# Will this change to a Trainium2 kernel pass its check?

The kernel runs 3 model parts in a row (internlm, longf, tinymoe) on the 8 cores of one Trainium2 chip. It is written with Tile and Bass and kept as a source tree under src/, which a build step joins into one file. The check builds it, runs it in the instruction-level simulator with the race detector on, and compares the outputs with a reference. The source before the change passes.

## The change

~~~diff
--- a/src/common/exchange.py
+++ b/src/common/exchange.py
@@ -3,7 +3,7 @@
 from src.common.types import CHIP
 class Exchange:
     def __init__(self, tc, handle, spare):
-        self.tc, self.handle, self.used, self.sent = tc, handle, spare, []
+        self.tc, self.handle, self.used = tc, handle, spare
     def _send(self, out, src, **pattern):
         sem = self.handle.sems[self.used]
         self.used += 1
@@ -12,10 +12,9 @@
     def to_first(self, wholes, pairs):
         sem = self.handle.sems[self.used]
         self.used += 1
-        self.sent.append((sem, first.send(self.tc, self.handle, sem, pairs), wholes))
-        return self.sent[-1]
-    def collect(self, store):
-        first.collect(self.tc, self.handle, self.sent, store)
+        return sem, first.send(self.tc, self.handle, sem, pairs), wholes
+    def collect(self, received, store):
+        first.collect(self.tc, self.handle, received, store)
     def gather(self, out, src, pattern, **sizes):
         self._send(out, src, repeat=pattern, sizes=sizes)
     def scatter(self, out, src, pattern, **sizes):
--- a/src/common/stream.py
+++ b/src/common/stream.py
@@ -8,7 +8,7 @@
     src: Any
     queue: str = "sync"
 class Stream:
-    def __init__(self, tc, marks, ring=48, soft=8):
+    def __init__(self, tc, marks, ring=16, soft=4):
         self.tc, self.nc, self.marks, self.count = tc, tc.nc, marks, 0
         self.hard = cycle([tc.alloc_semaphore(f"stream_{n}") for n in range(ring)])
         self.soft = cycle([tc.alloc_semaphore(f"soft_{n}") for n in range(soft)])
--- a/src/internlm/output.py
+++ b/src/internlm/output.py
@@ -1,5 +1,5 @@
 from src.common.evac import copy
-from src.common.first import collect, on_first
+from src.common.first import on_first
 from src.common.pe import chain
 from src.common.types import CORES, F32, P
 from src.internlm.config import QUERIES, READ
@@ -35,5 +35,5 @@
             rows = k.outs[0][i * P : (i + 1) * P, READ:]
             k.nc.sync.dma_start(out=rows, in_=t[:].rearrange("t r c -> t (r c)"))
         k.nc.sync.dma_start(out=k.outs[0][0:P, 0:READ], in_=plan.y_near[0][:].rearrange("t r c -> t (r c)"))
-    collect(k.tc, link.handle, [plan.landed], store)
+    link.collect([plan.landed], store)
 
--- a/src/longf/own.py
+++ b/src/longf/own.py
@@ -54,7 +54,7 @@
     standardize_pairs(k.nc, plan.wide[:], bank[:].rearrange("p b c -> p (b c)"), EPS, plan.scratch.take(), k.consts.half[:])
     for out, op, n in ((plan.wide, ALU.mult, 0), (plan.y, ALU.add, 1)):
         k.nc.vector.tensor_tensor(out[:], plan.wide[:], plan.norms[:, n, :], op)
-    link.to_first([plan.midT_all[:]], [(lambda rank: plan.midT_all[:, rank], plan.y[:].rearrange("p (s t) -> p s t", s=STEPS))])
+    plan.landed = link.to_first([plan.midT_all[:]], [(lambda rank: plan.midT_all[:, rank], plan.y[:].rearrange("p (s t) -> p s t", s=STEPS))])
 def store_output(k, plan):
     rows = k.outs[1][:, :].rearrange("(r t) (h c) -> h t r c", t=OWN, h=2)
     for h in range(2):
--- a/src/schedule.py
+++ b/src/schedule.py
@@ -70,12 +70,11 @@
     def longf(self):
         k, p = self.k, self.two
         def near_links():
-            one = self.one
-            arrivals = (p.near_mix_all, p.near_parts, p.near_sum, one.mix_all[-1], one.y_near[-1], one.y_near[0], *one.y_far)
-            self.connect([t[:] for t in arrivals], 6, "near")
+            arrivals = (p.near_mix_all, p.near_parts, p.near_sum, self.one.mix_all[-1], self.one.y_near[-1])
+            self.connect([t[:] for t in arrivals], 5, "near")
         def last_links():
-            arrivals = (p.mix_all, p.midT_all, p.parts, self.three.parts, self.three.y_all)
-            self.connect([t[:] for t in arrivals], 6, "last")
+            three, far = self.three, (*self.one.y_far, self.one.y_near[0])
+            self.connect([t[:] for t in (p.mix_all, p.midT_all, p.parts, three.parts, three.y_all, *far)], 7, "last")
         group = attention2.near_group()
         tile = attention2.tile_group
         near_steps = (
@@ -144,7 +143,7 @@
         last_steps = (
             lambda: (output3.partial(k, p, self.sums), output3.scatter(self.link, p)),
             lambda: output3.finish(k, self.link, p),
-            lambda: self.link.collect(lambda: (own.store_output(k, self.two), output3.store(k, p))),
+            lambda: self.link.collect([self.two.landed, p.landed], lambda: (own.store_output(k, self.two), output3.store(k, p))),
         )
         return {
             "load_small": lambda: self.load(loads3.small_loads(k, p)),
--- a/src/score.py
+++ b/src/score.py
@@ -75,14 +75,14 @@
     near(1), far_out(3), near(2), near_out(0), near(3), near(4), near(5), near(6),
     flip2(3), project2(3), load_small(),
     near(7), flip_heads2(3), far_out(4), far_out(0), load_own(),
-    near(8), load_lift(2, after=3), load_lower(1, after=3), store_near(4), send_far(), links(1),
+    near(8), load_lift(2, after=3), load_lower(1, after=3), store_near(4), links(1),
 )
 TINYMOE = (
     flip3(), flip_weights2(0), weigh2(1), mix2(0), lift(0, 0), scales(), flip_weights2(1), weigh2(2), lift(0, 1), mix2(1),
     factors(), flip_weights2(2), weigh2(3), lift(0, 2), mix2(2), lift(0, 3), flip_weights2(3), mix2(3), own(0), gate(0),
-    load_lower(2), load_lift(3), store_far(), lift(1), gate(1), load_lift(4), spread_norm(0), spread_norm(1),
-    lower(0), load_lower(3), lift(2), own(1), gate(2), lower(1), load_lower(4), own(2), expert(3), expert(4),
+    load_lower(2), load_lift(3), lift(1), gate(1), load_lift(4), spread_norm(0), spread_norm(1),
+    lower(0), load_lower(3), lift(2), own(1), gate(2), lower(1), load_lower(4), own(2), expert(3),
     own_lift(0), own_lift(1), own_lift(2), own_lower(0), own_lower(1), own_lower(2), own_lower(3), own_lower(4),
-    own_lower(5), own(3), lower(4), finish(0), own(4), finish(1), finish(2),
+    own_lower(5), own(3), send_far(), store_far(), expert(4), own(4), lower(4), finish(0), finish(1), finish(2),
 )
 
--- a/src/tinymoe/output.py
+++ b/src/tinymoe/output.py
@@ -9,7 +9,7 @@
     link.scatter(plan.parts[:], plan.part[:], "R t (S c) -> S t R c")
 def finish(k, link, plan):
     add_parts(k.nc, plan.total[:], plan.parts[:])
-    link.to_first([plan.y_all[:]], [(lambda rank: plan.y_all[:, rank, :], plan.total[:])])
+    plan.landed = link.to_first([plan.y_all[:]], [(lambda rank: plan.y_all[:, rank, :], plan.total[:])])
 def store(k, plan):
     columns = k.outs[2][:, :].rearrange("t (r c) -> t r c", r=CORES)
     k.nc.sync.dma_start(out=columns[:, 0, :], in_=plan.total[:])
~~~

## Review

The diff moves send_far and store_far late in src/score.py, hands collect an explicit list and shrinks the Stream semaphore rings. Starting from those names in the diff: where are they defined and used across src/, and which tiles do they reach?

~~~text
$ grep -rnE 'send_far|store_far|landed|to_first|collect|y_far|y_near|midT_all|Exchange\(|Stream\(|\.sent\b' src
src/tinymoe/output.py:12:    link.to_first([plan.y_all[:]], [(lambda rank: plan.y_all[:, rank, :], plan.total[:])])
src/score.py:22:send_far = step("send_far")
src/score.py:24:store_far = step("store_far")
src/score.py:78:    near(8), load_lift(2, after=3), load_lower(1, after=3), store_near(4), send_far(), links(1),
src/score.py:83:    load_lower(2), load_lift(3), store_far(), lift(1), gate(1), load_lift(4), spread_norm(0), spread_norm(1),
src/schedule.py:48:        self.connect([t[:] for t in self.one.mix_all[:-1] + self.one.y_near[1:-1]], 2 * TILES1 - 3, spare=LATER_SENDS)
src/schedule.py:66:            "send_far": lambda: output1.send_far(self.link, p),
src/schedule.py:68:            "store_far": lambda: output1.store_far(k, self.link, p),
src/schedule.py:74:            arrivals = (p.near_mix_all, p.near_parts, p.near_sum, one.mix_all[-1], one.y_near[-1], one.y_near[0], *one.y_far)
src/schedule.py:77:            arrivals = (p.mix_all, p.midT_all, p.parts, self.three.parts, self.three.y_all)
src/schedule.py:147:            lambda: self.link.collect(lambda: (own.store_output(k, self.two), output3.store(k, p))),
src/internlm/output.py:2:from src.common.first import collect, on_first
src/internlm/output.py:14:        copy(k.nc, "act", plan.y_near[0][:, 0, :], out[:])
src/internlm/output.py:18:    link.gather(plan.y_near[i][:], y[:], "R t c -> S t R c")
src/internlm/output.py:21:    copy(k.nc, "act", plan.y_far[i][:, 0, :], out[:])
src/internlm/output.py:22:def send_far(link, plan):
src/internlm/output.py:23:    tiles = [*plan.y_far, plan.y_near[0]]
src/internlm/output.py:25:    plan.landed = link.to_first([t[:, 1:, :] for t in tiles], pairs)
src/internlm/output.py:30:            k.nc.sync.dma_start(out=rows, in_=plan.y_near[i][:].rearrange("t r c -> t (r c)"))
src/internlm/output.py:32:def store_far(k, link, plan):
src/internlm/output.py:34:        for i, t in enumerate(plan.y_far):
src/internlm/output.py:37:        k.nc.sync.dma_start(out=k.outs[0][0:P, 0:READ], in_=plan.y_near[0][:].rearrange("t r c -> t (r c)"))
src/internlm/output.py:38:    collect(k.tc, link.handle, [plan.landed], store)
src/internlm/plan.py:27:        self.y_near = [a.sbuf("y_near", [P, CORES, NEAR_COLUMNS], BF16, at[i], "load-attn2") for i in tiles]
src/internlm/plan.py:28:        self.y_far = [a.sbuf("y_far", [P, CORES, FAR_COLUMNS], BF16, at[i] + 1536, "load-attn2") for i in tiles]
src/common/first.py:25:def collect(tc, handle, received, store):
src/common/exchange.py:6:        self.tc, self.handle, self.used, self.sent = tc, handle, spare, []
src/common/exchange.py:12:    def to_first(self, wholes, pairs):
src/common/exchange.py:15:        self.sent.append((sem, first.send(self.tc, self.handle, sem, pairs), wholes))
src/common/exchange.py:16:        return self.sent[-1]
src/common/exchange.py:17:    def collect(self, store):
src/common/exchange.py:18:        first.collect(self.tc, self.handle, self.sent, store)
src/common/exchange.py:25:    with tc.collective(replica_groups=CHIP, shared_outs=outs, sems=sends + spare, stream=stream) as handle:
src/common/exchange.py:26:        yield Exchange(tc, handle, spare)
src/common/program.py:12:        self.stream = Stream(tc, self.marks)
src/longf/tokens.py:6:    return before.y_near[FIRST_TILE + j][:].rearrange("t r c -> t (r c)")
src/longf/plan.py:60:        self.midT_all = s.take("mid2T_all", [P, CORES, STEPS, OWN], BF16, "attn2-ffn2")
src/longf/own.py:25:    link.gather(plan.midT_all[:], plan.midT[:], "R p s t -> S p R s t")
src/longf/own.py:35:    chain(k.nc, bank[:], [(plan.w_up[:, s, f * P : (f + 1) * P], plan.midT_all[:, :, s, :]) for s in range(STEPS)])
src/longf/own.py:57:    link.to_first([plan.midT_all[:]], [(lambda rank: plan.midT_all[:, rank], plan.y[:].rearrange("p (s t) -> p s t", s=STEPS))])
(41 lines in all)
~~~

The list shows y_far and y_near placed by hand at src/internlm/plan.py:27-28 with the phase label load-attn2, and midT_all reached by both a gather and a to_first. From that list, which addresses does at give, and which tiles share the file?

~~~text
$ cat -n src/internlm/plan.py | sed -n '1,60p'
1	from src.common.arena import A, B, C, D, Ring
2	from src.common.memory import GATHERED, WORK, WORK_END, X_OWN, Y_ALL
3	from src.common.types import BF16, CORES, F32, P
4	from src.internlm.config import ANGLE_PARTS, CHUNKS, FAR_COLUMNS, HEAD, NEAR_COLUMNS, QUERIES, STEPS, TILES, TURNED, WEIGHTS, WIDTH
5	ORDER = (1, 2, 3, 4, 0)
6	class Plan:
7	    def __init__(self, k):
8	        a = k.arena
9	        tiles = range(TILES)
10	        self.x = [a.sbuf("x", [P, WIDTH], BF16, C + 4096 * i, "load-attn1") for i in tiles]
11	        size, at, self.w = STEPS // CHUNKS, C + 20_480, []
12	        for c in range(CHUNKS):
13	            self.w.append([])
14	            for name, width in WEIGHTS:
15	                self.w[c].append(a.sbuf(name, [P, size, width], BF16, at, "load-attn1"))
16	                at += size * width * 2
17	        self.xT = Ring(a, "xT", [P, STEPS, P], BF16, D, 2, "attn1")
18	        self.mix_all = [a.sbuf("mix_all", [P, CORES, QUERIES, P], BF16, GATHERED + 4096 * i, "load-proj1") for i in tiles]
19	        s = k.area(D + 28_672, D + 36_864)
20	        self.w_near = s.take("w_near", [P, CORES, QUERIES, NEAR_COLUMNS], BF16, "load-proj1")
21	        self.w_far = s.take("w_far", [P, CORES, QUERIES, FAR_COLUMNS], BF16, "load-proj1")
22	        self.y = Ring(a, "y", [P, NEAR_COLUMNS], BF16, B + 24_576, 3, "proj1-attn2")
23	        s = k.area(X_OWN, Y_ALL)
24	        self.x_near = s.take("x_near", [P, TILES, NEAR_COLUMNS], BF16, "load-proj1")
25	        self.x_far = s.take("x_far", [P, TILES, FAR_COLUMNS], BF16, "load-proj1")
26	        at = [Y_ALL + 4096 * ORDER.index(i) for i in tiles]
27	        self.y_near = [a.sbuf("y_near", [P, CORES, NEAR_COLUMNS], BF16, at[i], "load-attn2") for i in tiles]
28	        self.y_far = [a.sbuf("y_far", [P, CORES, FAR_COLUMNS], BF16, at[i] + 1536, "load-attn2") for i in tiles]
29	        self.junk = Ring(a, "junk", [P, WIDTH], BF16, A + 24_576, 1, "load")
30	        self.gain_wide = a.sbuf("gain_wide", [P, STEPS], F32, A + 28_672, "load")
31	        s = k.area(WORK, WORK_END)
32	        self.gain = s.take("gain", [P, STEPS], BF16, "load-attn1")
33	        self.angles = [
34	            [s.take(name, [P, len(part), HEAD // 2], BF16, "load-attn1") for name in ("cos", "sin")] for part in ANGLE_PARTS
35	        ]
36	        self.root = s.take("root", [P, TILES], F32, "load-attn1")
37	        self.mean_square = s.take("mean_square", [P, TILES], F32, "load-attn1")
38	        self.raw = s.ring("raw", [P, TURNED, HEAD], BF16, 1, "attn1")
39	        self.qk = s.ring("qk", [P, TURNED, HEAD], BF16, 1, "attn1")
40	        self.part = s.ring("part", [P, 2, TURNED, HEAD], BF16, 1, "attn1")
41	        self.qkT = s.take("qkT", [P, TILES, TURNED, P], BF16, "attn1")
42	        self.v = s.take("v", [P, TILES, HEAD], BF16, "attn1")
43	        self.weights = s.ring("weights", [P, TILES, P], BF16, 2, "attn1")
44	        self.weightsT = s.ring("weightsT", [P, TILES, QUERIES, P], BF16, 1, "attn1")
45	        self.small = s.ring("small", [P, 4, QUERIES], F32, 4, "attn1")
46	        self.mix = s.ring("mix", [P, QUERIES, P], BF16, 3, "attn1")
47	        self.flipped, self.projected, self.heads, self.scored, self.weighted = {}, {}, {}, {}, {}
48	    def angles_of(self, i):
49	        part = next(n for n, tiles in enumerate(ANGLE_PARTS) if i in tiles)
50	        return [t[:, i - ANGLE_PARTS[part][0], :] for t in self.angles[part]]
~~~

The plan answers that y_near[i] lies at Y_ALL + 4096 * ORDER.index(i) and y_far[i] 1536 bytes above it, both labelled load-attn2. From Y_ALL and the arena bases printed there: what are their numeric values, and which plans take addresses from them?

~~~text
$ grep -rnE 'Y_ALL|X_OWN|GATHERED|WORK_END|^[A-Z_, 0-9]+ = |area\(|from src.common.(arena|memory)' src
src/tinymoe/tokens.py:6:SOURCE_STEPS = SOURCE_WIDTH // P
src/tinymoe/config.py:1:TOKENS = 96
src/tinymoe/config.py:2:WIDTH = 1536
src/tinymoe/config.py:3:SOURCE_WIDTH = 768
src/tinymoe/config.py:4:EXPERTS = 5
src/tinymoe/config.py:5:HIDDEN = 512
src/tinymoe/config.py:6:STEPS = WIDTH // 128
src/tinymoe/config.py:7:HIDDEN_STEPS = HIDDEN // 128
src/tinymoe/config.py:8:COLUMNS = WIDTH // 8
src/tinymoe/config.py:9:BANK_COLUMNS = 512
src/tinymoe/config.py:10:EPS = 1e-6
src/tinymoe/plan.py:1:from src.common.arena import A, B, C, D
src/tinymoe/plan.py:2:from src.common.memory import GATHERED, WORK, WORK_END
src/tinymoe/plan.py:5:MATRIX = 12_288
src/tinymoe/plan.py:6:PLACES = (
src/tinymoe/plan.py:21:        s = k.area(WORK + 2048, WORK_END - 1760)
src/tinymoe/plan.py:28:        d = k.area(D + 3520, GATHERED)
src/tinymoe/plan.py:35:        self.hidden = k.area(D, D + 1536).ring("hidden3", [P, HIDDEN_STEPS, TOKENS], BF16, 2, "moe-moe2")
src/tinymoe/plan.py:38:        s = k.area(GATHERED, GATHERED + 10_240)
src/tinymoe/loads.py:3:PIECES = 2
src/tinymoe/pipeline.py:4:WIDE = [P, HIDDEN_STEPS, TOKENS]
src/main.py:3:EIGHT = ("core_a", "core_b", "hbm")
src/score.py:58:INTERNLM = (
src/score.py:68:CROSSING = (
src/score.py:72:LONGF = (
src/score.py:80:TINYMOE = (
src/schedule.py:28:QUARTER = STEPS1 // 4
src/schedule.py:29:LATER_SENDS = 12
src/internlm/tokens.py:7:HALF = STEPS // 2
src/internlm/config.py:1:TOKENS = 640
src/internlm/config.py:2:WIDTH = 2048
src/internlm/config.py:3:TILES = TOKENS // 128
src/internlm/config.py:4:EPS = 1e-6
src/internlm/config.py:5:SCALE = 0.088388348
src/internlm/config.py:6:HEAD = 128
src/internlm/config.py:7:QUERIES = 2
src/internlm/config.py:8:STEPS = WIDTH // 128
src/internlm/config.py:9:TURNED = QUERIES + 1
src/internlm/config.py:10:QKV = (QUERIES + 2) * HEAD
src/internlm/config.py:11:WEIGHTS = (("w_q", QUERIES * HEAD), ("w_k", HEAD), ("w_v", HEAD))
(135 lines in all)
~~~

The result was cut at 40 of 135 lines; it shows that src/tinymoe/plan.py imports the bases from src/common/memory.py and src/common/arena.py, but no values. From those two imports: what do the lines of src/common/memory.py say for bases?

~~~text
$ grep -rnE '^[A-Za-z_, 0-9]+ = |sems|for_|alloc_semaphore|ring=|class Phase|def |life|place|keep|cycle|increment|wait|clear' src/common/memory.py
3:WEIGHTS2 = CONSTANTS_END
4:X_OWN = WEIGHTS2 + 23_040
5:Y_ALL = X_OWN + 2560
6:BIASES = Y_ALL + 5 * 4096
7:WORK = BIASES + 1792
8:WORK_END = END
9:EARLY = C
10:LATE = C + 12_288
11:GATHERED = D + 8192
~~~

The earlier cut result shows that src/tinymoe/plan.py takes places from A, B, C, D, GATHERED and WORK. From that, the later y_far reads are the concern: which tinymoe tiles lie in those areas, and with which phase labels?

~~~text
$ cat -n src/tinymoe/plan.py | sed -n '1,55p'
1	from src.common.arena import A, B, C, D
2	from src.common.memory import GATHERED, WORK, WORK_END
3	from src.common.types import BF16, CORES, F32, P
4	from src.tinymoe.config import COLUMNS, EXPERTS, HIDDEN, HIDDEN_STEPS, SOURCE_WIDTH, STEPS, TOKENS, WIDTH
5	MATRIX = 12_288
6	PLACES = (
7	    (A, "attn1-moe", A + 2 * MATRIX, "attn1-moe"),
8	    (B, "load-moe", B + 2 * MATRIX, "crit2-moe"),
9	    (C + MATRIX, "ffn2-moe", C, "moe"),
10	    (A, "moe2", A + 2 * MATRIX, "moe2"),
11	    (B, "moe2", B + 2 * MATRIX, "moe2"),
12	)
13	class Plan:
14	    def __init__(self, k):
15	        a = k.arena
16	        self.gate, self.up, self.down = [], [], []
17	        for lift, lift_life, lower, lower_life in PLACES:
18	            self.gate.append(a.sbuf("gate", [P, STEPS, HIDDEN], BF16, lift, lift_life))
19	            self.up.append(a.sbuf("up", [P, STEPS, HIDDEN], BF16, lift + MATRIX, lift_life))
20	            self.down.append(a.sbuf("down", [P, HIDDEN_STEPS, WIDTH], BF16, lower, lower_life))
21	        s = k.area(WORK + 2048, WORK_END - 1760)
22	        self.gated = s.ring("gated", [P, HIDDEN_STEPS, TOKENS], F32, 2, "moe-moe2")
23	        self.lifted = s.ring("lifted", [P, HIDDEN_STEPS, TOKENS], F32, 2, "moe-moe2")
24	        self.hT = s.take("hT", [P, STEPS, TOKENS], BF16, "moe-moe2")
25	        self.root = s.take("root3", [P, TOKENS], F32, "moe-moe2")
26	        self.factor = s.take("factor", [P, EXPERTS, TOKENS], F32, "moe-moe2")
27	        source = SOURCE_WIDTH // P
28	        d = k.area(D + 3520, GATHERED)
29	        self.scale = d.take("scale3", [TOKENS, 1], F32, "moe")
30	        self.high = d.take("high", [TOKENS, 1], BF16, "moe")
31	        self.low = d.take("low", [TOKENS, 1], F32, "moe")
32	        self.scales = d.take("scales", [TOKENS, 2, TOKENS], BF16, "moe")
33	        self.yT = d.take("yT", [P, source, TOKENS], BF16, "moe")
34	        self.squares = d.take("squares", [P, source, TOKENS], BF16, "moe")
35	        self.hidden = k.area(D, D + 1536).ring("hidden3", [P, HIDDEN_STEPS, TOKENS], BF16, 2, "moe-moe2")
36	        self.gain = s.take("gain3", [P, STEPS // 2, 2], BF16, "attn2-moe2")
37	        self.gates = s.take("gates", [TOKENS, EXPERTS], BF16, "attn2-moe2")
38	        s = k.area(GATHERED, GATHERED + 10_240)
39	        self.parts = s.take("parts3", [TOKENS, CORES, COLUMNS], BF16, "ffn2-out")
40	        self.y_all = s.take("y3_all", [TOKENS, CORES, COLUMNS], BF16, "ffn2-out")
41	        self.total = s.take("total3", [TOKENS, COLUMNS], BF16, "ffn2-out")
42	        self.part = a.sbuf("part3", [TOKENS, WIDTH], BF16, C, "moe2-out")
~~~

The memory lines put Y_ALL at X_OWN + 2560, then five slots of 4096 bytes to BIASES; the tinymoe plan names no tile there. The label load-attn2 ends early, so from midT_all at src/longf/plan.py:60: which longf tiles reuse Y_ALL after attn2?

~~~text
$ cat -n src/longf/plan.py | sed -n '1,80p'
1	from src.common.arena import D
2	from src.common.memory import BIASES, EARLY, GATHERED, LATE, WEIGHTS2, WORK, WORK_END, X_OWN, Y_ALL
3	from src.common.types import BF16, CORES, F32, P
4	from src.longf.config import HALF, HEADS, HIDDEN_STEPS, NEAR, NEAR_TILES, OWN, OWN_COLUMNS, QKV, ROWS, STEPS, TILES, TOKENS, WIDTH
5	class Plan:
6	    def __init__(self, k):
7	        a = k.arena
8	        s = k.area(WEIGHTS2, X_OWN)
9	        self.w_qkv = s.take("w2_qkv", [P, STEPS, QKV], BF16, "load-attn2")
10	        self.w_o = s.take("w2_o", [P, STEPS, WIDTH], BF16, "load-ffn2")
11	        self.w_up = s.take("w2_up", [P, STEPS, HIDDEN_STEPS * P], BF16, "load-ffn2")
12	        self.w_down = s.take("w2_down", [P, HIDDEN_STEPS, WIDTH], BF16, "load-ffn2")
13	        s = k.area(BIASES, WORK)
14	        self.rows = s.take("rows", [ROWS, WIDTH], BF16, "load-ffn2")
15	        self.b_up = s.take("b_up", [HIDDEN_STEPS, P], BF16, "load-ffn2")
16	        self._attention(k)
17	        self._near(k)
18	        self._own(k)
19	    def _attention(self, k):
20	        s = k.area(EARLY, LATE)
21	        self.weights = s.ring("weights2", [P, 3, P], BF16, 4, "attn2-crit2")
22	        self.weightsT = s.ring("weights2T", [P, 3, P], BF16, 4, "attn2-crit2")
23	        self.small = s.ring("small2", [P, 4, HEADS], F32, 4, "attn2-crit2")
24	        self.qkv = s.take("qkv2", [P, TILES, QKV], BF16, "attn2-crit2")
25	        self.qkT = s.take("qk2T", [P, 2, TOKENS], BF16, "attn2-crit2")
26	        s = k.area(WORK, WORK_END - 1760)
27	        self.mix = s.take("mix2", [P, TOKENS], BF16, "attn2-ffn2")
28	        self.mix_all = s.take("mix2_all", [P, CORES, OWN], BF16, "attn2-ffn2")
29	        self.near_wide = s.take("near_wide", [NEAR, WIDTH], BF16, "crit2")
30	        self.scored, self.weighted, self.flipped = {}, {}, {}
31	    def _near(self, k):
32	        s = k.area(LATE, LATE + 24_576)
33	        self.xT = s.ring("x2T", [P, STEPS, P], BF16, 2, "attn2-crit2")
34	        self.near_mix = s.take("near_mix", [P, NEAR], BF16, "attn2-crit2")
35	        self.near_mix_all = s.take("near_mix_all", [P, CORES, NEAR], BF16, "attn2-crit2")
36	        self.near_mask = s.take("near_mask", [NEAR, NEAR_TILES * P], BF16, "attn2-crit2")
37	        self.picks = [s.take("pick", [P, NEAR], BF16, "attn2-crit2") for _ in range(2)]
38	        self.near_hidden = s.take("near_hidden", [P, HIDDEN_STEPS, NEAR], BF16, "crit2")
39	        self.near_midT = s.take("near_midT", [P, STEPS, NEAR], BF16, "crit2")
40	        self.near_part = s.take("near_part", [NEAR, WIDTH], BF16, "crit2")
41	        self.near_parts = s.take("near_parts", [NEAR, CORES, OWN_COLUMNS], BF16, "attn2-crit2")
42	        self.near_sum = s.take("near_sum", [NEAR, CORES, OWN_COLUMNS + 6], F32, "attn2-crit2")
43	        self.near_total = s.take("near_total", [NEAR, OWN_COLUMNS + 6], F32, "crit2")
44	        s = k.area(D + 1536, D + 3520)
45	        self.norms = s.take("norms", [P, 2, HALF], BF16, "attn2-ffn2")
46	        self.params = s.take("params", [P, 2 * STEPS + 1, 8], F32, "attn2-ffn2")
47	        s = k.area(WORK_END - 1760, WORK_END)
48	        self.scratch = s.ring("scratch2", [P, 24], F32, 2, "crit2-ffn2")
49	    def _own(self, k):
50	        s = k.area(Y_ALL + 12_288, BIASES)
51	        self.part = s.take("part2", [P, CORES, STEPS, OWN], BF16, "ffn2")
52	        self.midT = s.take("mid2T", [P, STEPS, OWN], BF16, "ffn2")
53	        s = k.area(X_OWN, Y_ALL)
54	        self.total = s.take("total2", [P, STEPS, OWN], BF16, "ffn2")
55	        s = k.area(WEIGHTS2, WEIGHTS2 + 4608)
56	        self.hidden = s.take("hidden2", [P, HIDDEN_STEPS, TOKENS], BF16, "ffn2-out")
57	        self.wide = s.take("wide2", [P, HALF], BF16, "ffn2-out")
58	        self.y = s.take("y2", [P, HALF], BF16, "ffn2-out")
59	        s = k.area(GATHERED + 12_288, GATHERED + 20_480)
60	        self.midT_all = s.take("mid2T_all", [P, CORES, STEPS, OWN], BF16, "attn2-ffn2")
61	        self.x_own = s.take("x2_own", [P, HALF], BF16, "attn2-ffn2")
62	        self.eighth = s.take("b_down_eighth", [P, STEPS], F32, "attn2-ffn2")
63	        s = k.area(D + 28_672, D + 36_864)
64	        self.parts = s.take("parts2", [P, CORES, STEPS * OWN], BF16, "attn2-ffn2")
~~~

The longf plan puts part2 and mid2T at Y_ALL + 12288, which are slots 3 and 4, the places of tile 4 and tile 0, for phase ffn2. From part and midT there: which own steps write and read them in src/longf/own.py, and in what order?

~~~text
$ cat -n src/longf/own.py | sed -n '1,66p'
1	from src.common.evac import copy
2	from src.common.norms import add_parts, scale_and_shift, standardize_pairs
3	from src.common.pe import chain, cut, flip
4	from src.common.types import ALU, BF16, CORES, F32, FN, P
5	from src.longf.config import EPS, HALF, HIDDEN_STEPS, NORMS, OWN, ROW_DOWN, ROW_NORMS, ROW_O, ROWS, STEPS, TOKENS, WORKERS
6	from src.longf.params import norm_of, up_bias
7	BLOCKS = HALF // P
8	LAST = ("g_m", "b_m")
9	def project(k, plan):
10	    out = k.lone.take("out2", [P, HALF], F32)
11	    k.nc.tensor.matmul(out[:], lhsT=k.consts.ident[:], rhs=plan.x_own[:], start=True, stop=False, skip_group_check=True)
12	    pairs = [(k.consts.row(ROW_O, ROWS, OWN), plan.rows[:]), *((plan.mix_all[:, r, :], plan.w_o[:, r, :]) for r in range(WORKERS))]
13	    for n, (lhsT, w) in enumerate(pairs):
14	        for h in range(2):
15	            columns, last = w[:, h * HALF : (h + 1) * HALF], n == len(pairs) - 1
16	            k.nc.tensor.matmul(out[h * OWN : (h + 1) * OWN, :], lhsT=lhsT, rhs=columns, start=False, stop=last, skip_group_check=True)
17	    standardize_pairs(k.nc, plan.wide[:], out[:], EPS, plan.scratch.take(), k.consts.half[:])
18	def gather_mid(k, link, plan):
19	    bank = k.lone.take("flip", [P, BLOCKS, P], BF16)
20	    flip(k.nc, bank, cut(plan.wide[:]), k.consts.ident)
21	    for s in range(STEPS):
22	        h, b = divmod(s, BLOCKS)
23	        gain, bias = norm_of(plan, "a", s)
24	        scale_and_shift(k.nc, ("dve", "act")[h], plan.midT[:, s, :], bank[:, b, h * OWN : (h + 1) * OWN], gain, bias)
25	    link.gather(plan.midT_all[:], plan.midT[:], "R p s t -> S p R s t")
26	    k.nc.vector.tensor_single_scalar(plan.eighth[:], plan.params[:, 0:STEPS, ROW_DOWN], 1.0 / CORES, ALU.mult)
27	def spread_norm(k, plan, n):
28	    out = k.sums.take("spread", [P, HALF], F32)
29	    for h in range(2):
30	        row = k.consts.row(ROW_NORMS + NORMS.index(LAST[n]), ROWS, OWN)
31	        chain(k.nc, out[h * OWN : (h + 1) * OWN, :], [(row, plan.rows[:, h * HALF : (h + 1) * HALF])])
32	    copy(k.nc, "act", plan.norms[:, n, :], out[:])
33	def lift(k, plan, f):
34	    bank = k.own.take("hidden2", [P, TOKENS], F32)
35	    chain(k.nc, bank[:], [(plan.w_up[:, s, f * P : (f + 1) * P], plan.midT_all[:, :, s, :]) for s in range(STEPS)])
36	    k.nc.scalar.activation(plan.hidden[:, f, :], bank[:], FN.Gelu_apprx_tanh, bias=up_bias(plan, f))
37	def lower(k, plan, s):
38	    bank = k.own.take("down2", [P, TOKENS], F32)
39	    chain(k.nc, bank[:], [(plan.w_down[:, f, s * P : (s + 1) * P], plan.hidden[:, f, :]) for f in range(HIDDEN_STEPS)])
40	    sums, bias = bank[:].rearrange("p (r t) -> p r t", t=OWN), plan.eighth[:, s : s + 1]
41	    if s % 2:
42	        k.nc.scalar.activation(plan.part[:, :, s, :], sums, FN.Identity, bias=bias)
43	    else:
44	        k.nc.vector.tensor_scalar_add(plan.part[:, :, s, :], sums, bias)
45	def scatter_parts(link, plan):
46	    link.scatter(plan.parts[:], plan.part[:].rearrange("p r s t -> p r (s t)"), "R p S c -> S p R c")
47	def finish(k, link, plan):
48	    add_parts(k.nc, plan.total[:].rearrange("p s t -> p (s t)"), plan.parts[:])
49	    bank = k.lone.take("rows", [P, BLOCKS, P], F32)
50	    for s in range(STEPS):
51	        h, b = divmod(s, BLOCKS)
52	        pairs = [(t[:, s, :], k.consts.ident[:]) for t in (plan.midT, plan.total)]
53	        chain(k.nc, bank[h * OWN : (h + 1) * OWN, b, :], pairs)
54	    standardize_pairs(k.nc, plan.wide[:], bank[:].rearrange("p b c -> p (b c)"), EPS, plan.scratch.take(), k.consts.half[:])
55	    for out, op, n in ((plan.wide, ALU.mult, 0), (plan.y, ALU.add, 1)):
56	        k.nc.vector.tensor_tensor(out[:], plan.wide[:], plan.norms[:, n, :], op)
57	    link.to_first([plan.midT_all[:]], [(lambda rank: plan.midT_all[:, rank], plan.y[:].rearrange("p (s t) -> p s t", s=STEPS))])
58	def store_output(k, plan):
59	    rows = k.outs[1][:, :].rearrange("(r t) (h c) -> h t r c", t=OWN, h=2)
60	    for h in range(2):
61	        half = slice(h * OWN, (h + 1) * OWN)
62	        k.nc.sync.dma_start(out=rows[h][:, 0, :], in_=plan.y[half, :])
63	        k.nc.scalar.dma_start(out=rows[h][:, 1:, :], in_=plan.midT_all[half, 1:].rearrange("p r s t -> p r (s t)"))
~~~

The own.py lines show lower writing part2, gather_mid writing mid2T and finish reading it; own step numbers are still unknown. From the own and own_lower names of the score hunk: which functions stand behind them in src/schedule.py?

~~~text
$ cat -n src/schedule.py | sed -n '82,161p'
82	            lambda: near.begin_projection(k, p, self.one),
83	            lambda: near.end_projection(k, p),
84	            lambda: near.norm_mid(k, p),
85	            lambda: near.flip_mid(k, p),
86	            lambda: near.lift(k, p),
87	            lambda: near.begin_lower(k, p),
88	            lambda: near.lower(k, self.link, p),
89	            lambda: near.sum_parts(k, self.link, p),
90	            lambda: near.finish(k, p),
91	        )
92	        near_attention = (
93	            lambda: attention2.score_heads(k, p, group),
94	            lambda: attention2.soften(k, p, group),
95	            lambda: attention2.flip_weights(k, p, group),
96	            lambda: (attention2.mix_values(k, p, group, p.near_mix[:]), attention2.gather_near(self.link, p)),
97	        )
98	        own_steps = (
99	            lambda: attention2.scatter_own(self.link, p),
100	            lambda: own.project(k, p),
101	            lambda: own.gather_mid(k, self.link, p),
102	            lambda: own.scatter_parts(self.link, p),
103	            lambda: own.finish(k, self.link, p),
104	        )
105	        return {
106	            "mark": lambda n: k.marks.pass_by(k.nc.tensor, n),
107	            "late_consts": lambda: k.consts.late(),
108	            "warm": lambda n: keep_warm(k.nc, k.flips.take("warm", [P, 512], F32)[:], p.w_o[:, 0, 0:512], 2 * n),
109	            "near_consts": lambda: near.constants(k, p),
110	            "flip_rows": lambda: params2.flip_rows(k, p),
111	            "spread_norm": lambda n: own.spread_norm(k, p, n),
112	            "flip2": lambda j: tokens2.flip_tokens(k, p, self.one, j),
113	            "project2": lambda j: qkv2.project(k, p, j),
114	            "flip_heads2": lambda j: qkv2.flip_heads(k, p, j),
115	            "links": lambda n: (near_links, last_links)[n](),
116	            "load_heads": lambda: self.load(loads2.head_loads(k, p, self.pool_core)),
117	            "load_biases": lambda: self.load(loads2.bias_loads(k, p, self.core)),
118	            "load_rows": lambda: self.load(loads2.row_loads(k, p)),
119	            "load_own": lambda: loads2.load_own_rows(k, p, self.one),
120	            "weigh2": lambda j: attention2.weigh(k, p, tile(j)),
121	            "flip_weights2": lambda j: attention2.flip_weights(k, p, tile(j)),
122	            "mix2": lambda j: attention2.mix_values(k, p, tile(j), p.mix[:, j * 128 : (j + 1) * 128]),
123	            "near_attend": lambda n: near_attention[n](),
124	            "near": lambda n: near_steps[n](),
125	            "own": lambda n: own_steps[n](),
126	            "own_lift": lambda f: own.lift(k, p, f),
127	            "own_lower": lambda s: own.lower(k, p, s),
128	        }
129	    def tinymoe(self):
130	        k, p = self.k, self.three
131	        sums, hidden = {}, {}
132	        def lift(x, *quarters):
133	            for quarter in quarters or range(4):
134	                experts3.lift(k, p, x, quarter, sums.setdefault(x, []))
135	        def gate(x):
136	            hidden[x] = experts3.gate(k, p, x, sums[x])
137	        pipeline = Pipeline(k.tc)
138	        def step(x):
139	            hidden[x] = pipeline.step(k, p, x, hidden[x - 1], self.sums)
140	        def lower(x):
141	            if x == 0:
142	                self.sums = experts3.output_banks(k)
143	            experts3.lower(k, p, x, hidden[x], self.sums)
144	        last_steps = (
145	            lambda: (output3.partial(k, p, self.sums), output3.scatter(self.link, p)),
146	            lambda: output3.finish(k, self.link, p),
147	            lambda: self.link.collect(lambda: (own.store_output(k, self.two), output3.store(k, p))),
148	        )
149	        return {
150	            "load_small": lambda: self.load(loads3.small_loads(k, p)),
151	            "load_lift": lambda x, *which: self.load(loads3.lift_loads(k, p, x, which or (0, 1))),
152	            "load_lower": lambda x: self.load(loads3.lower_loads(k, p, x)),
153	            "flip3": lambda: tokens3.flip_tokens(k, p, self.two),
154	            "scales": lambda: tokens3.scales(k, p),
155	            "factors": lambda: tokens3.factors(k, p),
156	            "lift": lift,
157	            "gate": gate,
158	            "lower": lower,
159	            "expert": step,
160	            "finish": lambda n: last_steps[n](),
161	        }
~~~

The schedule shows own(2) as gather_mid and own_lower as own.lower, both now ahead of send_far in src/score.py. The plans allocate by a.sbuf with life labels, so: what does the class behind arena, in src/common/arena.py, do with address and label, and what does it record or release?

~~~text
$ grep -rnE '^' src/common/arena.py
1:from math import prod
2:from src.common.types import BYTES
3:SLOT = 36_864
4:A, B, C, D = (n * SLOT for n in range(4))
5:SMALL = 4 * SLOT
6:END = 212_800
7:BANK = 2048
8:PHASES = ("load", "attn1", "proj1", "attn2", "crit2", "ffn2", "moe", "moe2", "out")
9:def size_of(shape, dtype):
10:    return -(-prod(shape[1:]) * BYTES[dtype] // 32) * 32
11:class Arena:
12:    def __init__(self, tc, stack):
13:        self.pool = stack.enter_context(tc.sbuf_pool(name="arena", bufs=1))
14:        self.banks = stack.enter_context(tc.psum_pool(name="banks", bufs=1))
15:        self.spots = []
16:        self.count = 0
17:    def fresh(self, name):
18:        self.count += 1
19:        return f"{name}_{self.count}"
20:    def claim(self, name, at, size, life):
21:        first, last = (PHASES.index(x) for x in (life.split("-") * 2)[:2])
22:        assert at % 32 == 0 and at + size <= END, (name, at, size)
23:        for other, lo, hi, since, until in self.spots:
24:            clash = at < hi and lo < at + size and first <= until and since <= last
25:            assert not clash, f"{name} and {other} share bytes"
26:        self.spots.append((name, at, at + size, first, last))
27:    def put(self, name, shape, dtype, at):
28:        label = self.fresh(name)
29:        return self.pool.tile(list(shape), dtype, name=label, tag=label, offset=at)
30:    def sbuf(self, name, shape, dtype, at, life):
31:        self.claim(name, at, size_of(shape, dtype), life)
32:        return self.put(name, shape, dtype, at)
33:    def psum(self, name, shape, dtype, bank):
34:        assert bank + -(-prod(shape[1:]) * BYTES[dtype] // BANK) <= 8, name
35:        label = self.fresh(name)
36:        return self.banks.tile(list(shape), dtype, name=label, tag=label, offset=bank * BANK)
37:class Area:
38:    def __init__(self, arena, start, end):
39:        self.arena, self.at, self.end = arena, start, end
40:    def _room(self, name, shape, dtype, count=1):
(64 lines in all)
~~~

Arena.claim compares byte ranges and the written labels, not the program's reads, and put passes a fixed offset to pool.tile; part2 thus can share bytes with y_far[4] and y_near[0]. From pool.tile with offset: how does Tile order or refuse two tiles that share bytes?

~~~text
$ grep -rnE 'overlap|same bytes|share (the )?bytes|offset=|last read|released|tile.*deadlock|stale|superseded|another tensor|use after|recycle' docs
(library or docs, not printed)
~~~

The lines shown do not settle it; docs/trainium-docs/programming-models/02-tile.md line 29 names a section on tile offsets. From that pointer: what does the page say of tiles on the same bytes and of release after a last access?

~~~text
$ grep -rnE 'offset|same bytes|cycle|deadlock|releas' docs/trainium-docs/programming-models/02-tile.md
(library or docs, not printed)
~~~

The page, line 48, says of pool tiles placed with offset= that the first write into one waits for the last use of the tiles that were written earlier on the same bytes. So mid2T would wait for y_far[0]: from link.gather, link.scatter and first.send, which engine or section carries each, and is program order fixed per engine?

~~~text
$ grep -rnE 'gpsimd|manual_schedule|tile_critical|handle\.[a-z_]+\(|sync\.dma_start|reuse_waits|dep\(|with tc\.|with k\.tc' src
src/tinymoe/tokens.py:22:    nc.gpsimd.tensor_tensor(plan.scale[:], plan.scale[:], k.consts.half[:TOKENS, :], ALU.pow)
src/tinymoe/output.py:15:    k.nc.sync.dma_start(out=columns[:, 0, :], in_=plan.total[:])
src/tinymoe/output.py:16:    k.nc.sync.dma_start(out=columns[:, 1:, :], in_=plan.y_all[:, 1:, :])
src/tinymoe/loads.py:6:    yield Load(plan.gain, plan.gain[:], k.ins["tinymoe_g_m"][:].rearrange("(s p b) -> p s b", p=P, b=2), "gpsimd")
src/tinymoe/pipeline.py:21:        with k.tc.tile_critical(name=f"expert_{x}", done=done):
src/schedule.py:32:        self.k, self.core, self.pool_core = k, k.nc.sync.partition_id(), k.nc.gpsimd.partition_id()
src/schedule.py:163:    with tc.manual_schedule():
src/internlm/tokens.py:24:    k.nc.gpsimd.tensor_copy(plan.x_near[:, i, :], plan.x[i][:, near_columns(core)])
src/internlm/tokens.py:25:    k.nc.gpsimd.tensor_copy(plan.x_far[:, i, :], plan.x[i][:, far_columns(core)])
src/internlm/output.py:30:            k.nc.sync.dma_start(out=rows, in_=plan.y_near[i][:].rearrange("t r c -> t (r c)"))
src/internlm/output.py:36:            k.nc.sync.dma_start(out=rows, in_=t[:].rearrange("t r c -> t (r c)"))
src/internlm/output.py:37:        k.nc.sync.dma_start(out=k.outs[0][0:P, 0:READ], in_=plan.y_near[0][:].rearrange("t r c -> t (r c)"))
src/internlm/loads.py:28:        yield Load(tile, tile[:], src, "gpsimd")
src/common/first.py:14:            handle.wait_entry_barrier(synchronizes=[landing(0) for landing, _ in pairs])
src/common/first.py:18:            handle.remote_dma(landing(rank), src, remote_sem=sem, pid=first.pnc, routing_id=first.rid, dma_engine_mask=mask)
src/common/first.py:29:                handle.wait_inc(sem, gain, acquire=landings)
src/common/stream.py:17:            group = [(next(self.soft if load.queue == "gpsimd" else self.hard), load) for load in group]
src/common/stream.py:19:            with self.tc.tile_critical(name=f"load_{self.count}", done={(sem, 16): [load.tile] for sem, load in group}):
src/common/consts.py:4:    nc.gpsimd.affine_select(
src/common/consts.py:16:        nc.gpsimd.memset(self.ident[:], 1.0)
src/common/consts.py:18:        nc.gpsimd.memset(self.upto[:], 0.0)
src/common/consts.py:20:        nc.gpsimd.memset(self.half[:], -0.5)
src/common/consts.py:21:        nc.gpsimd.memset(self.eighth[:], 1.0 / CORES)
src/common/consts.py:24:        self.nc.gpsimd.memset(self.one[:], 1.0)
src/common/consts.py:25:        self.nc.gpsimd.memset(self.since[:], 0.0)
src/common/exchange.py:10:        got = self.handle.remote_dma_broadcast_einops(out, src, remote_sem=sem, **pattern)
src/common/exchange.py:11:        self.handle.wait_inc(sem, got, acquire=[out])
src/common/exchange.py:25:    with tc.collective(replica_groups=CHIP, shared_outs=outs, sems=sends + spare, stream=stream) as handle:
src/common/norms.py:5:    nc.gpsimd.tensor_scalar_add(out, value, eps)
src/common/norms.py:6:    nc.gpsimd.tensor_tensor(out, out, half, ALU.pow)
src/common/norms.py:14:    nc.gpsimd.tensor_tensor(root, safe, half, ALU.pow)
src/common/norms.py:34:    nc.gpsimd.tensor_tensor(root, var, half, ALU.pow)
src/longf/near.py:15:        nc.gpsimd.memset(pick[:], 1.0)
src/longf/near.py:17:    nc.gpsimd.memset(plan.near_mask[:], 0.0)
src/longf/own.py:62:        k.nc.sync.dma_start(out=rows[h][:, 0, :], in_=plan.y[half, :])
src/longf/loads.py:14:        yield Load(plan.w_qkv, plan.w_qkv[:, :, columns], by_step(k.ins[f"longf_w_{name}"][:, mine]), "gpsimd")
src/longf/loads.py:16:    k.nc.gpsimd.memset(plan.rows[ROW_QKV : ROW_QKV + 1, 3 * HEAD_COLUMNS :], 0.0)
src/longf/loads.py:33:            k.nc.sync.dma_start(out=plan.x_own[h * OWN : (h + 1) * OWN, :], in_=rows[:, h * HALF : (h + 1) * HALF])
~~~

The last result shows a manual_schedule section (src/schedule.py:163) and gather, scatter and first.send using the collective handle (src/common/exchange.py:10, src/common/first.py:18); the engine behind that handle was not seen. Open: shrunken rings, explicit collect list, moved expert(4), link arrivals. Does the byte reuse between y_far and mid2T or part2 decide the outcome?

## Verdict

1. The change moves send_far and store_far in src/score.py behind own(2), own_lower(0) to own_lower(5) and own(3).
2. src/internlm/plan.py:26-28 puts y_far[4] and y_near[0], y_far[0] in slots 3 and 4 of Y_ALL, that is from Y_ALL + 12288 and Y_ALL + 16384, with life load-attn2. src/longf/plan.py:50-52 puts part2 and mid2T from Y_ALL + 12288 to BIASES at phase ffn2. The arena's claim compares byte ranges and labels, so it does not see the later reads.
3. Before, send_far and store_far stood ahead of own(2), so the last uses of those tiles preceded the first writes of mid2T (src/longf/own.py:24) and part2 (own.py:42, 44).
4. Now own(2) and own_lower write first. The Tile page says of pool tiles placed with offset= that the first write into one waits for the last use of the tiles that were written earlier on the same bytes. That last use is send_far and store_far.
5. src/schedule.py:163 sets manual_schedule, so program order likely holds per engine. gather, scatter and first.send go through the collective handle; its transfers are likely in one queue. The gather of mid2T and the scatter of part2 wait for the new tiles, these wait for the release of the old ones, and send_far stands behind both transfers: a cycle.
6. Still open, weighed lower: the rings of 16 and 4 semaphores, the explicit collect list, the moved expert(4), and the arrivals of last_links.

Forecast: deadlock.

## The check

~~~text
tile_stack_internlm_longf_tinymoe.py: 39 modules, 1415 lines
E   concourse.bass_interp.DeadlockException: Deadlock detected!
E   Tile mid2T_72_186 (needed by I-2522, InstTensorScalarPtr from src/common/norms.py:22) is waiting for a slot of tag 'mid2T_72' (without tag= or offset=, a tile's tag is its name) of pool 'arena' (bufs=1); live tiles on the bytes of that tag's free slots: y_far_32_146.
E   If tiles on the same bytes must be live at the same time, give one of them other bytes, for example with offset= or a larger ring window.
Core 0 deadlocked waiting for tile slot mid2T_72_186 (space=SB, bytes=98304, tag=Some("mid2T_72_arena_97")) in I-2522
(cores stuck: [0]; every core's waits and its program are in check.log)
1 failed
~~~

## Finding the cause

The check answers yes: mid2T_72_186 needs bytes on which y_far_32_146 is live, as the last uses now come later. From the areas in both plans: which other lines place tiles with Y_ALL, X_OWN or ORDER, and might part2 and mid2T take free bytes?

~~~text
$ grep -rnE '\bY_ALL\b|\bX_OWN\b|\bORDER\b|\bBIASES\b|\bWEIGHTS2\b|CONSTANTS_END|NEAR_COLUMNS =|FAR_COLUMNS =|^READ =|^OWN =|^HALF =' src
src/internlm/tokens.py:7:HALF = STEPS // 2
src/internlm/config.py:14:READ = 768
src/internlm/config.py:15:NEAR_COLUMNS = READ // 8
src/internlm/config.py:16:FAR_COLUMNS = (WIDTH - READ) // 8
src/internlm/plan.py:2:from src.common.memory import GATHERED, WORK, WORK_END, X_OWN, Y_ALL
src/internlm/plan.py:5:ORDER = (1, 2, 3, 4, 0)
src/internlm/plan.py:23:        s = k.area(X_OWN, Y_ALL)
src/internlm/plan.py:26:        at = [Y_ALL + 4096 * ORDER.index(i) for i in tiles]
src/common/memory.py:2:from src.common.program import CONSTANTS_END
src/common/memory.py:3:WEIGHTS2 = CONSTANTS_END
src/common/memory.py:4:X_OWN = WEIGHTS2 + 23_040
src/common/memory.py:5:Y_ALL = X_OWN + 2560
src/common/memory.py:6:BIASES = Y_ALL + 5 * 4096
src/common/memory.py:7:WORK = BIASES + 1792
src/common/program.py:5:CONSTANTS_END = SMALL + 1088
src/common/program.py:10:        self.consts = Consts(self.nc, Area(self.arena, SMALL, CONSTANTS_END))
src/common/program.py:26:    def area(self, start=CONSTANTS_END, end=END):
src/longf/config.py:11:OWN = TOKENS // 8
src/longf/config.py:12:HALF = WIDTH // 2
src/longf/plan.py:2:from src.common.memory import BIASES, EARLY, GATHERED, LATE, WEIGHTS2, WORK, WORK_END, X_OWN, Y_ALL
src/longf/plan.py:8:        s = k.area(WEIGHTS2, X_OWN)
src/longf/plan.py:13:        s = k.area(BIASES, WORK)
src/longf/plan.py:50:        s = k.area(Y_ALL + 12_288, BIASES)
src/longf/plan.py:53:        s = k.area(X_OWN, Y_ALL)
src/longf/plan.py:55:        s = k.area(WEIGHTS2, WEIGHTS2 + 4608)
~~~

Column and token counts set the sizes of part2, mid2T, y_near and y_far, which decide whether new places fit. From the import in src/longf/plan.py:4: which values does src/longf/config.py give for STEPS, OWN, TOKENS and WIDTH?

~~~text
$ grep -rnE ' = ' src/longf/config.py
1:TOKENS = 512
2:WIDTH = 768
3:TILES = TOKENS // 128
4:HEAD = 64
5:HEADS = 2
6:WORKERS = 6
7:STEPS = WIDTH // 128
8:QKV = 3 * HEADS * HEAD
9:HIDDEN = 3072
10:HIDDEN_STEPS = HIDDEN // 8 // 128
11:OWN = TOKENS // 8
12:HALF = WIDTH // 2
13:SCALE = 0.125
14:EPS = 1e-5
15:WINDOW = 128
16:FIRST_TILE = 1
17:NEAR = 96
18:NEAR_TILES = 3
19:OWN_COLUMNS = WIDTH // 8
20:NORMS = ("g_a", "b_a", "g_m", "b_m")
21:ROW_QKV, ROW_O, ROW_DOWN, ROW_NORMS = 0, 1, 2, 3
22:ROWS = ROW_NORMS + len(NORMS)
~~~

Y_ALL holds 20480 bytes with NEAR_COLUMNS 96 and FAR_COLUMNS 160; part2 takes 8*6*64*2 = 6144 bytes per partition and mid2T 6*64*2 = 768. From the diff's ring=16 and soft=4: how does Stream reuse its semaphores, which a cured build would then reach?

~~~text
$ cat -n src/common/stream.py | sed -n '1,45p'
1	from dataclasses import dataclass
2	from itertools import cycle, groupby
3	from typing import Any
4	@dataclass(frozen=True)
5	class Load:
6	    tile: Any
7	    out: Any
8	    src: Any
9	    queue: str = "sync"
10	class Stream:
11	    def __init__(self, tc, marks, ring=16, soft=4):
12	        self.tc, self.nc, self.marks, self.count = tc, tc.nc, marks, 0
13	        self.hard = cycle([tc.alloc_semaphore(f"stream_{n}") for n in range(ring)])
14	        self.soft = cycle([tc.alloc_semaphore(f"soft_{n}") for n in range(soft)])
15	    def load(self, loads, mark=None):
16	        for _, group in groupby(loads, key=lambda load: id(load.tile)):
17	            group = [(next(self.soft if load.queue == "gpsimd" else self.hard), load) for load in group]
18	            self.count += 1
19	            with self.tc.tile_critical(name=f"load_{self.count}", done={(sem, 16): [load.tile] for sem, load in group}):
20	                if mark is not None:
21	                    self.marks.hold(getattr(self.nc, group[0][1].queue), mark)
22	                for sem, load in group:
23	                    getattr(self.nc, load.queue).dma_start(out=load.out, in_=load.src).then_inc(sem, 16)
~~~

store_far and send_far act on y_far and y_near[0], and far_out reads x_far, which lies in the area from X_OWN to Y_ALL. From those names in the diff: which lines in src/internlm/output.py write, read and store these tiles, and when is x_far read last?

~~~text
$ cat -n src/internlm/output.py | sed -n '1,40p'
1	from src.common.evac import copy
2	from src.common.first import on_first
3	from src.common.pe import chain
4	from src.common.types import CORES, F32, P
5	from src.internlm.config import QUERIES, READ
6	def project_columns(k, plan, i, w, x):
7	    out = k.outputs.take("proj", [P, x.shape[-1]], F32)
8	    heads = [(plan.mix_all[i][:, r, g, :], w[:, r, g, :]) for r in range(CORES) for g in range(QUERIES)]
9	    chain(k.nc, out[:], [(k.consts.ident[:], x), *heads])
10	    return out
11	def project_near(k, link, plan, i):
12	    out = project_columns(k, plan, i, plan.w_near, plan.x_near[:, i, :])
13	    if i == 0:
14	        copy(k.nc, "act", plan.y_near[0][:, 0, :], out[:])
15	        return
16	    y = plan.y.take()
17	    copy(k.nc, "dve", y[:], out[:])
18	    link.gather(plan.y_near[i][:], y[:], "R t c -> S t R c")
19	def project_far(k, plan, i):
20	    out = project_columns(k, plan, i, plan.w_far, plan.x_far[:, i, :])
21	    copy(k.nc, "act", plan.y_far[i][:, 0, :], out[:])
22	def send_far(link, plan):
23	    tiles = [*plan.y_far, plan.y_near[0]]
24	    pairs = [((lambda rank, t=t: t[:, rank, :]), t[:, 0, :]) for t in tiles]
25	    plan.landed = link.to_first([t[:, 1:, :] for t in tiles], pairs)
26	def store_near(k, plan, tiles):
27	    def store():
28	        for i in tiles:
29	            rows = k.outs[0][i * P : (i + 1) * P, 0:READ]
30	            k.nc.sync.dma_start(out=rows, in_=plan.y_near[i][:].rearrange("t r c -> t (r c)"))
31	    on_first(k.tc, store)
32	def store_far(k, link, plan):
33	    def store():
34	        for i, t in enumerate(plan.y_far):
35	            rows = k.outs[0][i * P : (i + 1) * P, READ:]
36	            k.nc.sync.dma_start(out=rows, in_=t[:].rearrange("t r c -> t (r c)"))
37	        k.nc.sync.dma_start(out=k.outs[0][0:P, 0:READ], in_=plan.y_near[0][:].rearrange("t r c -> t (r c)"))
38	    link.collect([plan.landed], store)
~~~

link.collect now serves two separate lists, and the semaphores come from handle.sems by self.used. From to_first and collect in the diff: what do src/common/first.py's send and collect wait for?

~~~text
$ cat -n src/common/first.py | sed -n '1,40p'
1	from concourse.replica_groups import PhysicalAddress, get_dma_mask_from_physical, logical_to_physical_core_id
2	from src.common.types import CORES, ENGINE
3	NODE = 128
4	def arms(tc, *engines):
5	    for arm in tc.SwitchCoreId(list(engines), n=NODE):
6	        yield arm.logical % CORES, arm
7	def route(arm):
8	    phys = int(logical_to_physical_core_id(arm.logical - arm.logical % CORES, arm.node_id_4))
9	    return PhysicalAddress.from_phys(phys, node_id=arm.node_id_4), get_dma_mask_from_physical(arm.pa.phys, phys)
10	def send(tc, handle, sem, pairs):
11	    gains = 0
12	    for rank, arm in arms(tc, ENGINE.Pool):
13	        if rank == 0:
14	            handle.wait_entry_barrier(synchronizes=[landing(0) for landing, _ in pairs])
15	            continue
16	        first, mask = route(arm)
17	        for landing, src in pairs:
18	            handle.remote_dma(landing(rank), src, remote_sem=sem, pid=first.pnc, routing_id=first.rid, dma_engine_mask=mask)
19	        gains += mask.bit_count() * len(pairs) if arm.logical < CORES else 0
20	    return gains
21	def on_first(tc, store):
22	    for rank, _ in arms(tc, ENGINE.SP):
23	        if rank == 0:
24	            store()
25	def collect(tc, handle, received, store):
26	    for rank, _ in arms(tc, ENGINE.Pool, ENGINE.SP, ENGINE.Activation):
27	        if rank == 0:
28	            for sem, gain, landings in received:
29	                handle.wait_inc(sem, gain, acquire=landings)
30	            store()
~~~

The order of steps decides whether y_near, y_far and x_far still have uses behind own(2). From the score hunk of the diff: which full order does src/score.py now give for CROSSING, LONGF and TINYMOE?

~~~text
$ cat -n src/score.py | sed -n '56,90p'
56	load_lift = step("load_lift")
57	load_lower = step("load_lower")
58	INTERNLM = (
59	    stats(0), flip(0), stats(1), fold(0), fold(1), load_w_o(), load_biases(), load_rows(), load_lift(0, 0),
60	    project(0, 0), project(0, 1), flip(1), project(0, 2), project(0, 3), turn(0), stats(2), load_heads(),
61	    project(1, 0), project(1, 1), flip(2), project(1, 2), flip_heads(0), weigh(0), project(1, 3), turn(1), stats(3),
62	    project(2, 0), project(2, 1), flip_heads(1), flip_weights(0), flip(3), weigh(1), mix(0), project(2, 2), project(2, 3),
63	    turn(2), stats(4), late_consts(),
64	    project(3, 0), flip_heads(2), flip_weights(1), project(3, 1), mix(1), weigh(2), flip(4), project(3, 2), project(3, 3),
65	    turn(3), flip_weights(2), project(4, 0), flip_heads(3), mix(2), weigh(3), project(4, 1), project(4, 2), project(4, 3),
66	    flip_weights(3), turn(4), mix(3), flip_heads(4), begin_weights(4), near_out(1), near_out(2), end_weights(4), near_out(3),
67	)
68	CROSSING = (
69	    links(0), near_consts(), flip2(0), project2(0), flip2(1), flip_heads2(0), project2(1), flip2(2), mark(1),
70	    load_lift(0, 1, after=1), store_near(1, 2, 3), flip_heads2(1), project2(2), flip_weights(4), flip_heads2(2),
71	)
72	LONGF = (
73	    near_attend(0), mix(4), near_attend(1), near(0), near_attend(2), near_attend(3),
74	    flip_rows(), weigh2(0), mark(2), load_lift(1, after=2), load_lower(0, after=2), far_out(1), far_out(2), near_out(4),
75	    near(1), far_out(3), near(2), near_out(0), near(3), near(4), near(5), near(6),
76	    flip2(3), project2(3), load_small(),
77	    near(7), flip_heads2(3), far_out(4), far_out(0), load_own(),
78	    near(8), load_lift(2, after=3), load_lower(1, after=3), store_near(4), links(1),
79	)
80	TINYMOE = (
81	    flip3(), flip_weights2(0), weigh2(1), mix2(0), lift(0, 0), scales(), flip_weights2(1), weigh2(2), lift(0, 1), mix2(1),
82	    factors(), flip_weights2(2), weigh2(3), lift(0, 2), mix2(2), lift(0, 3), flip_weights2(3), mix2(3), own(0), gate(0),
83	    load_lower(2), load_lift(3), lift(1), gate(1), load_lift(4), spread_norm(0), spread_norm(1),
84	    lower(0), load_lower(3), lift(2), own(1), gate(2), lower(1), load_lower(4), own(2), expert(3),
85	    own_lift(0), own_lift(1), own_lift(2), own_lower(0), own_lower(1), own_lower(2), own_lower(3), own_lower(4),
86	    own_lower(5), own(3), send_far(), store_far(), expert(4), own(4), lower(4), finish(0), finish(1), finish(2),
87	)
~~~

The score order puts far_out(0) and store_near(4) before own(2), so y_near[1] to y_near[4] and x_far have no later step there. From expert(4), now behind send_far: which tiles does src/tinymoe/pipeline.py hold through its critical section, and could they meet part2?

~~~text
$ cat -n src/tinymoe/pipeline.py | sed -n '1,75p'
1	from src.common.types import ALU, FN, P
2	from src.tinymoe.config import HIDDEN_STEPS, TOKENS
3	from src.tinymoe.experts import lift_banks, lift_matrix, lower
4	WIDE = [P, HIDDEN_STEPS, TOKENS]
5	class Pipeline:
6	    def __init__(self, tc):
7	        self.lifted, self.scaled, self.opened, self.closed, self.lowered = (
8	            tc.alloc_semaphore(f"expert_{name}") for name in ("lifted", "scaled", "opened", "closed", "lowered")
9	        )
10	    def step(self, k, plan, x, before, sums):
11	        nc = k.nc
12	        banks, gated, lifted, hidden = lift_banks(k), plan.gated.take(), plan.lifted.take(), plan.hidden.take()
13	        matrices = (plan.gate[x], plan.up[x])
14	        done = {
15	            (self.lifted, 2): list(matrices),
16	            (self.scaled, 2): [*banks, plan.root, plan.factor],
17	            (self.opened, 1): [],
18	            (self.closed, 1): [gated, lifted, hidden],
19	            (self.lowered, 1): [plan.down[x - 1], before, *sums, plan.hT],
20	        }
21	        with k.tc.tile_critical(name=f"expert_{x}", done=done):
22	            for w, bank in zip(matrices, banks):
23	                lift_matrix(k, plan, w, bank, range(HIDDEN_STEPS)).then_inc(self.lifted, 1)
24	            lower(k, plan, x - 1, before, sums).then_inc(self.lowered, 1)
25	            self._open(nc, plan, x, banks, gated, lifted, hidden)
26	        return hidden
27	    def _open(self, nc, plan, x, banks, gated, lifted, hidden):
28	        root, factor = (t.unsqueeze(1).to_broadcast(WIDE) for t in (plan.root[:], plan.factor[:, x, :]))
29	        nc.vector.wait_ge(self.lifted, 1)
30	        nc.vector.tensor_tensor(gated[:], banks[0][:], root, ALU.mult).then_inc(self.scaled, 1)
31	        nc.scalar.wait_ge(self.scaled, 1)
32	        nc.scalar.activation(gated[:], gated[:], FN.Silu).then_inc(self.opened, 1)
33	        nc.vector.wait_ge(self.lifted, 2)
34	        nc.vector.tensor_tensor(lifted[:], banks[1][:], factor, ALU.mult).then_inc(self.scaled, 1)
35	        nc.vector.wait_ge(self.scaled, 2)
36	        nc.vector.wait_ge(self.opened, 1)
37	        nc.vector.tensor_tensor(hidden[:], gated[:], lifted[:], ALU.mult).then_inc(self.closed, 1)
~~~

Moving mid2T to X_OWN needs the uses of x_near and x_far to be complete before it. From the names x_near and x_far in src/internlm/output.py: which other lines in src/ read or write these tiles?

~~~text
$ grep -rnE 'x_near|x_far|\.y_near\[|before\.|one\.y|\.midT\b|plan\.total|lone\b' src
src/tinymoe/tokens.py:10:        flip(k.nc, bank, [before.near_wide[:, pair_columns(n)] for n in mine], k.consts.ident)
src/tinymoe/output.py:11:    add_parts(k.nc, plan.total[:], plan.parts[:])
src/tinymoe/output.py:12:    plan.landed = link.to_first([plan.y_all[:]], [(lambda rank: plan.y_all[:, rank, :], plan.total[:])])
src/tinymoe/output.py:15:    k.nc.sync.dma_start(out=columns[:, 0, :], in_=plan.total[:])
src/schedule.py:48:        self.connect([t[:] for t in self.one.mix_all[:-1] + self.one.y_near[1:-1]], 2 * TILES1 - 3, spare=LATER_SENDS)
src/schedule.py:73:            arrivals = (p.near_mix_all, p.near_parts, p.near_sum, self.one.mix_all[-1], self.one.y_near[-1])
src/schedule.py:76:            three, far = self.three, (*self.one.y_far, self.one.y_near[0])
src/internlm/tokens.py:24:    k.nc.gpsimd.tensor_copy(plan.x_near[:, i, :], plan.x[i][:, near_columns(core)])
src/internlm/tokens.py:25:    k.nc.gpsimd.tensor_copy(plan.x_far[:, i, :], plan.x[i][:, far_columns(core)])
src/internlm/output.py:12:    out = project_columns(k, plan, i, plan.w_near, plan.x_near[:, i, :])
src/internlm/output.py:14:        copy(k.nc, "act", plan.y_near[0][:, 0, :], out[:])
src/internlm/output.py:18:    link.gather(plan.y_near[i][:], y[:], "R t c -> S t R c")
src/internlm/output.py:20:    out = project_columns(k, plan, i, plan.w_far, plan.x_far[:, i, :])
src/internlm/output.py:23:    tiles = [*plan.y_far, plan.y_near[0]]
src/internlm/output.py:30:            k.nc.sync.dma_start(out=rows, in_=plan.y_near[i][:].rearrange("t r c -> t (r c)"))
src/internlm/output.py:37:        k.nc.sync.dma_start(out=k.outs[0][0:P, 0:READ], in_=plan.y_near[0][:].rearrange("t r c -> t (r c)"))
src/internlm/plan.py:24:        self.x_near = s.take("x_near", [P, TILES, NEAR_COLUMNS], BF16, "load-proj1")
src/internlm/plan.py:25:        self.x_far = s.take("x_far", [P, TILES, FAR_COLUMNS], BF16, "load-proj1")
src/common/program.py:24:        self.lone = Banks(self.arena, [0])
src/longf/tokens.py:6:    return before.y_near[FIRST_TILE + j][:].rearrange("t r c -> t (r c)")
src/longf/plan.py:52:        self.midT = s.take("mid2T", [P, STEPS, OWN], BF16, "ffn2")
src/longf/own.py:10:    out = k.lone.take("out2", [P, HALF], F32)
src/longf/own.py:19:    bank = k.lone.take("flip", [P, BLOCKS, P], BF16)
src/longf/own.py:24:        scale_and_shift(k.nc, ("dve", "act")[h], plan.midT[:, s, :], bank[:, b, h * OWN : (h + 1) * OWN], gain, bias)
src/longf/own.py:25:    link.gather(plan.midT_all[:], plan.midT[:], "R p s t -> S p R s t")
src/longf/own.py:48:    add_parts(k.nc, plan.total[:].rearrange("p s t -> p (s t)"), plan.parts[:])
src/longf/own.py:49:    bank = k.lone.take("rows", [P, BLOCKS, P], F32)
src/longf/own.py:52:        pairs = [(t[:, s, :], k.consts.ident[:]) for t in (plan.midT, plan.total)]
~~~

The pipeline lines name no tile of Y_ALL or X_OWN, so expert(4) cannot meet part2 there; the uses of y_near[1] to y_near[4], x_near and x_far printed from src/internlm and src/longf/tokens.py belong to steps before own(2). Does repacking Y_ALL, with mid2T moved to X_OWN, let the build and the run finish?

The message names mid2T_72_186, needed by the scale_and_shift instruction of own(2), waiting for bytes on which y_far_32_146 is live. src/internlm/plan.py:26-28 and src/longf/plan.py:50-52 place mid2T and y_far[0] in slot 4 of Y_ALL. Moving send_far and store_far behind own(2) and own_lower in src/score.py put the last use of y_far after the first write of mid2T in the order written. part2 lies on y_far[4], y_near[0] and y_far[0] too. The late tiles take 5 * 2560 + 1536 = 14336 bytes; y_near[1] to y_near[4] take 4 * 1536 = 6144, which is the size of part2, 8 * 6 * 64 * 2. mid2T, 768 bytes, fits behind total2 in the 2560 bytes of X_OWN.

~~~diff
--- a/src/internlm/plan.py
+++ b/src/internlm/plan.py
@@ -2,7 +2,6 @@
 from src.common.memory import GATHERED, WORK, WORK_END, X_OWN, Y_ALL
 from src.common.types import BF16, CORES, F32, P
 from src.internlm.config import ANGLE_PARTS, CHUNKS, FAR_COLUMNS, HEAD, NEAR_COLUMNS, QUERIES, STEPS, TILES, TURNED, WEIGHTS, WIDTH
-ORDER = (1, 2, 3, 4, 0)
 class Plan:
     def __init__(self, k):
         a = k.arena
@@ -23,9 +22,9 @@
         s = k.area(X_OWN, Y_ALL)
         self.x_near = s.take("x_near", [P, TILES, NEAR_COLUMNS], BF16, "load-proj1")
         self.x_far = s.take("x_far", [P, TILES, FAR_COLUMNS], BF16, "load-proj1")
-        at = [Y_ALL + 4096 * ORDER.index(i) for i in tiles]
-        self.y_near = [a.sbuf("y_near", [P, CORES, NEAR_COLUMNS], BF16, at[i], "load-attn2") for i in tiles]
-        self.y_far = [a.sbuf("y_far", [P, CORES, FAR_COLUMNS], BF16, at[i] + 1536, "load-attn2") for i in tiles]
+        lives = ["load-attn2" if i else "load-moe2" for i in tiles]
+        self.y_near = [a.sbuf("y_near", [P, CORES, NEAR_COLUMNS], BF16, Y_ALL + 12_800 + 1536 * i, lives[i]) for i in tiles]
+        self.y_far = [a.sbuf("y_far", [P, CORES, FAR_COLUMNS], BF16, Y_ALL + 2560 * i, "load-moe2") for i in tiles]
         self.junk = Ring(a, "junk", [P, WIDTH], BF16, A + 24_576, 1, "load")
         self.gain_wide = a.sbuf("gain_wide", [P, STEPS], F32, A + 28_672, "load")
         s = k.area(WORK, WORK_END)
--- a/src/longf/plan.py
+++ b/src/longf/plan.py
@@ -47,11 +47,11 @@
         s = k.area(WORK_END - 1760, WORK_END)
         self.scratch = s.ring("scratch2", [P, 24], F32, 2, "crit2-ffn2")
     def _own(self, k):
-        s = k.area(Y_ALL + 12_288, BIASES)
+        s = k.area(Y_ALL + 14_336, BIASES)
         self.part = s.take("part2", [P, CORES, STEPS, OWN], BF16, "ffn2")
-        self.midT = s.take("mid2T", [P, STEPS, OWN], BF16, "ffn2")
         s = k.area(X_OWN, Y_ALL)
         self.total = s.take("total2", [P, STEPS, OWN], BF16, "ffn2")
+        self.midT = s.take("mid2T", [P, STEPS, OWN], BF16, "ffn2")
         s = k.area(WEIGHTS2, WEIGHTS2 + 4608)
         self.hidden = s.take("hidden2", [P, HIDDEN_STEPS, TOKENS], BF16, "ffn2-out")
         self.wide = s.take("wide2", [P, HALF], BF16, "ffn2-out")
~~~

The build likely gets past mid2T and part2, because no tile still in use after own(2) lies on their bytes. The run then likely passes with matching outputs; the smaller semaphore rings and the later far sends remain the risk that the reading did not close.

~~~text
tile_stack_internlm_longf_tinymoe.py: 39 modules, 1414 lines
Relative error of output 0 in the simulator: 3.731e-03
Relative error of output 1 in the simulator: 7.041e-03
Relative error of output 2 in the simulator: 8.213e-03
1 passed
~~~

The fix was run again with one part left out at a time (lines of the changed kernel):
- src/internlm/plan.py:5: not needed, the check passes without it.
- src/internlm/plan.py:26: needed; without it: E   concourse.bass_interp.DeadlockException: Deadlock detected!
- src/longf/plan.py:50: needed; without it: E   AssertionError: part2 and y_near share bytes
- src/longf/plan.py:52: needed; without it: E   AssertionError: mid2T ends at 195392, past 194624
- src/longf/plan.py:55: needed; without it: E   AttributeError: 'longf_plan__Plan' object has no attribute 'midT'

What is left of the fix, which passes:

~~~diff
--- a/src/internlm/plan.py
+++ b/src/internlm/plan.py
@@ -23,9 +23,9 @@
         s = k.area(X_OWN, Y_ALL)
         self.x_near = s.take("x_near", [P, TILES, NEAR_COLUMNS], BF16, "load-proj1")
         self.x_far = s.take("x_far", [P, TILES, FAR_COLUMNS], BF16, "load-proj1")
-        at = [Y_ALL + 4096 * ORDER.index(i) for i in tiles]
-        self.y_near = [a.sbuf("y_near", [P, CORES, NEAR_COLUMNS], BF16, at[i], "load-attn2") for i in tiles]
-        self.y_far = [a.sbuf("y_far", [P, CORES, FAR_COLUMNS], BF16, at[i] + 1536, "load-attn2") for i in tiles]
+        lives = ["load-attn2" if i else "load-moe2" for i in tiles]
+        self.y_near = [a.sbuf("y_near", [P, CORES, NEAR_COLUMNS], BF16, Y_ALL + 12_800 + 1536 * i, lives[i]) for i in tiles]
+        self.y_far = [a.sbuf("y_far", [P, CORES, FAR_COLUMNS], BF16, Y_ALL + 2560 * i, "load-moe2") for i in tiles]
         self.junk = Ring(a, "junk", [P, WIDTH], BF16, A + 24_576, 1, "load")
         self.gain_wide = a.sbuf("gain_wide", [P, STEPS], F32, A + 28_672, "load")
         s = k.area(WORK, WORK_END)
--- a/src/longf/plan.py
+++ b/src/longf/plan.py
@@ -47,11 +47,11 @@
         s = k.area(WORK_END - 1760, WORK_END)
         self.scratch = s.ring("scratch2", [P, 24], F32, 2, "crit2-ffn2")
     def _own(self, k):
-        s = k.area(Y_ALL + 12_288, BIASES)
+        s = k.area(Y_ALL + 14_336, BIASES)
         self.part = s.take("part2", [P, CORES, STEPS, OWN], BF16, "ffn2")
-        self.midT = s.take("mid2T", [P, STEPS, OWN], BF16, "ffn2")
         s = k.area(X_OWN, Y_ALL)
         self.total = s.take("total2", [P, STEPS, OWN], BF16, "ffn2")
+        self.midT = s.take("mid2T", [P, STEPS, OWN], BF16, "ffn2")
         s = k.area(WEIGHTS2, WEIGHTS2 + 4608)
         self.hidden = s.take("hidden2", [P, HIDDEN_STEPS, TOKENS], BF16, "ffn2-out")
         self.wide = s.take("wide2", [P, HALF], BF16, "ffn2-out")
~~~

## Why

In src/score.py the change put send_far and store_far behind own(2), whose gather_mid writes mid2T, and own_lower, which writes part2. By src/internlm/plan.py and src/longf/plan.py, mid2T lay on bytes of y_far[0], and part2 on bytes of y_far[4], y_near[0] and y_far[0], all still to be sent. The build deadlocked: mid2T_72_186 waited for a slot while y_far_32_146 was live on its bytes. Separate bytes, with the new order kept, made the check pass. With y_near and y_far in their old places it deadlocked again, although mid2T was off y_far's bytes; that line names no tile. The source before the change passed with the last uses of y_far and y_near[0] ahead of own(2), the repacked version with separate bytes; the check failed where those uses came later on shared bytes.

Read before the verdict: src/internlm/plan.py:1-60, src/tinymoe/plan.py:1-55, src/longf/plan.py:1-80, src/longf/own.py:1-66, src/schedule.py:82-161.
